# Will this change to a Trainium2 kernel pass its check?

The kernel runs 3 model parts in a row (switch, bloom560, glmedge) on the 8 cores of one Trainium2 chip. It is written with Tile and Bass and kept as a source tree under src/, which a build step joins into one file. The check builds it, runs it in the instruction-level simulator with the race detector on, and compares the outputs with a reference. The source before the change passes.

## The change

~~~diff
--- a/src/bloom560/attention.py
+++ b/src/bloom560/attention.py
@@ -32,18 +32,15 @@
     def sent(self, g, turned):
         out = self.k.a.mix2[64 * (g % 2) : 64 * (g % 2) + 64, :, 64 * (g // 2) : 64 * (g // 2) + 64]
         return out.rearrange("p s (b j) -> p b s j", b=2), turned.rearrange("p (b s j) -> p b s j", b=2, s=8)
-def attention(k, loads, biases):
+def attention(k, biases):
     k.dve.wait(k.nc.scalar, biases)
     k.dve.wait(k.nc.vector, biases)
     one, two = Projection(k, 0, (0, 1, 5, 7)), Projection(k, 1, (3, 1, 1, 3))
     one.project(K)
     one.project(Q)
     one.project(V)
-    def keys():
-        two.project(K, one.ticks[K])
-        k.pe.wait(k.nc.sync, k.pe.n)
-        loads()
     Attention(k, (one, two)).run({
-        1: one.turn, 3: keys, 4: lambda: two.project(Q), 5: lambda: two.project(V, two.ticks[K]), 6: lambda: two.turn(two.ticks[Q]),
+        1: one.turn, 3: lambda: two.project(K, one.ticks[K]), 4: lambda: two.project(Q),
+        5: lambda: two.project(V, two.ticks[K]), 6: lambda: two.turn(two.ticks[Q]),
     })
 
--- a/src/bloom560/outproj.py
+++ b/src/bloom560/outproj.py
@@ -17,7 +17,8 @@
     for lo, hi in HALVES:
         for r in range(8):
             last = nc.tensor.matmul(a.ps[:, lo:hi], a.got2[:, r, :], a.wo2[:, r, lo:hi], start=False, stop=r == 7, skip_group_check=True)
-        ticks.append(k.pe(last))
+            if r == 7 or not ticks:
+                ticks.append(k.pe(last))
     return ticks
 def norm(k, ticks):
     nc, a, pe, v, s, dve, act = k.nc, k.a, k.pe, k.nc.vector, k.nc.scalar, k.dve, k.act
--- a/src/bloom560/sections.py
+++ b/src/bloom560/sections.py
@@ -2,7 +2,7 @@
 from src.common.kernel import ACTF
 from src.common.norm import LN_EXP
 from src.common.order import finished, section
-from src.common.warm import touch, warm
+from src.common.warm import after, touch, warm
 from src.glmedge import front as glm_front
 from src.glmedge import load as glm_load
 from src.glmedge import mlp as glm_mlp
@@ -25,17 +25,19 @@
         pe="ps ident vrows wraw2 ba2 wext2 bx2 wqkv2 zall2_0 zall2_1 vt2 qa2 qb2 k2 p2 pt2 v2 nat2 zeros",
         act="ps zeros bias2 qa2 vt2 v2 s2 negm2 p2 pt2",
         dve="ps cols bias2 qb2 k2 alibi2 negm2 s2 pt2 rec2 nat2 mix2",
-        pool="strip3",
+        pool="strip3 zall2_1 seen",
     ):
         glm_front.constants(k)
-        def loads():
-            load.load_up(k, (2, 7))
-            load.load_row_biases(k)
-            load.load_down(k, range(4))
         touch(k, pe="wqkv2", act="qa2 vt2 v2 p2", dve="k2 qb2 s2 mix2")
         biases = prepare.biases(k)
         warm(k, 3, 8)
-        attention.attention(k, loads, biases)
+        after(k, k.nc.sync, "zall2_1")
+        load.load_up(k, (5, 6))
+        k.dve.wait(k.nc.sync, biases)
+        load.load_up(k, (2, 7))
+        load.load_row_biases(k)
+        load.load_down(k, range(5))
+        attention.attention(k, biases)
 def feed(k):
     nc = k.nc
     with section(
@@ -45,12 +47,12 @@
         dve="g3 g3f w3u",
     ):
         gain = glm_load.load_gain(k)
-        touch(k, pe="wo2 wu2_0 wu2_1 wu2_3 wu2_4 wu2_5 wu2_6 wd2_0 wd2_1", act="hid2", dve="z3 h3t")
+        touch(k, pe="wo2 wu2_0 wu2_3 wu2_5 wu2_6 wu2_2 wu2_7 wd2_0 wd2_1", act="hid2", dve="z3 h3t")
         outproj.begin(k)
         warm(k, 2, 3)
-        ticks = outproj.project(k)
-        k.pe.wait(nc.sync, ticks[0])
-        late = load.load_down(k, range(4, 8))
+        arrived, *ticks = outproj.project(k)
+        k.pe.wait(nc.sync, arrived)
+        late = load.load_down(k, range(5, 8))
         k.pe.wait(nc.sync, ticks[1])
         loaded = glm_load.load_gate_up(k) | {"g": gain}
         ready = outproj.norm(k, ticks)
--- a/src/common/constants.py
+++ b/src/common/constants.py
@@ -13,6 +13,7 @@
     ("ones", [128], BF),
     ("zeros", [512], BF),
     ("same16", [16], BF),
+    ("seen", [2], BF),
 )
 ALL = "ident flip below blocks ones zeros count pos16 counti"
 def build(k):
--- a/src/common/exchange.py
+++ b/src/common/exchange.py
@@ -31,8 +31,9 @@
     through_hbm = every is None
     every = k.nc.dram_tensor(f"{tile.display_name}_all", [8, 128, n], BF) if through_hbm else every
     rows = out[:, :].rearrange("(b r j) f -> b j r f", b=4, r=8)
-    sync.dma_start(out=rows[:, :, 0, :], in_=tile[:])
     def store(blocks):
+        if 0 in blocks:
+            sync.dma_start(out=rows[:, :, 0, :], in_=tile[:])
         for b in blocks:
             part = every[1:, 32 * b : 32 * b + 32, :].rearrange("r j f -> j r f") if through_hbm else every[32 * b : 32 * b + 32, 1:, :]
             sync.dma_start(out=rows[b, :, 1:, :], in_=part)
--- a/src/common/warm.py
+++ b/src/common/warm.py
@@ -12,4 +12,7 @@
             last = eng.activation(column(name), k.a.zeros[:, 0:1], ACTF.Copy) if eng is nc.scalar else eng.memset(column(name), 0.0)
         if names:
             c.wait(eng, c(last))
+def after(k, engine, name):
+    g = k.nc.gpsimd
+    k.pool.wait(engine, k.pool(g.tensor_copy(k.a.seen[0:1, 0:1], k.a.first_column(name)[0:1, :])))
 
--- a/src/glmedge/mlp.py
+++ b/src/glmedge/mlp.py
@@ -20,7 +20,7 @@
 def turn(k):
     nc, a, act = k.nc, k.a, k.act
     ticks = []
-    for half, bank in enumerate((2, 7)):
+    for half, bank in enumerate((5, 6)):
         out = a.bank(bank, dtype=BF)[:, 0:512]
         for t in range(4):
             last = nc.tensor.transpose(out[:, 128 * t : 128 * t + 128], a.x4n[:, 4 * half + t :: KT], a.ident[:])
@@ -36,7 +36,7 @@
             for m in range(first, first + n):
                 out = a.bank(3 + 2 * i + first // 4)[:, 128 * (m % 4) : 128 * (m % 4) + 128]
                 for t in range(KT):
-                    act.wait(nc.tensor, turned[t // 4])
+                    act.wait(nc.tensor, turned[i or t // 4])
                     last = nc.tensor.matmul(out, w[:, 0, t, 128 * m : 128 * m + 128], a.x4[:, t, :], start=t == 0, stop=t == KT - 1)
             tick = pe(last)
             pe.wait(v if i else s, tick)
@@ -47,10 +47,12 @@
                 act.wait(v, gate)
                 ticks.append(dve(v.tensor_tensor(hid[:, lo:hi], a.gate3[:, lo:hi], a.bank(5 + first // 4)[:, 0 : hi - lo], op=ALU.mult)))
     return ticks
+def residual(k):
+    a = k.a
+    for n in range(4):
+        k.nc.tensor.matmul(a.bank(BANKS[n]), a.own3[0:32, :], a.y1b[0:32, 512 * (n % 2) : 512 * (n % 2) + 512], start=True, stop=False)
 def down(k, hid):
     nc, a, pe = k.nc, k.a, k.pe
-    for n in range(4):
-        last = nc.tensor.matmul(a.bank(BANKS[n]), a.own3[0:32, :], a.y1b[0:32, 512 * (n % 2) : 512 * (n % 2) + 512], start=True, stop=False)
     for n in range(4):
         for m in range(FT):
             k.dve.wait(nc.tensor, hid[m // 4])
--- a/src/glmedge/sections.py
+++ b/src/glmedge/sections.py
@@ -10,7 +10,8 @@
     ):
         k.nc.scalar.preload_act_table_set("silu_and_others")
         touch(k, pe="w3g wd3 own3 y1b", act="x4 gate3 part3")
-        warm(k, 3, 14)
+        mlp.residual(k)
+        warm(k, 3, 8)
         turned = mlp.turn(k)
         k.pe.wait(k.nc.sync, k.pe.n)
         warm(k, 3, 3)
--- a/src/switch/experts.py
+++ b/src/switch/experts.py
@@ -34,7 +34,7 @@
         ticks.append(dve(v.tensor_tensor(a.hid1[:, m, 0:SLOTS], a.relu1[:, m % 2, :], out[:, 256 : 256 + SLOTS], op=ALU.mult)))
         next(aside, None)
     return ticks
-def down(k, hid, zeros):
+def down(k, hid, zeros, got):
     nc, a, pe = k.nc, k.a, k.pe
     k.pool.wait(nc.tensor, zeros)
     done = []
@@ -42,6 +42,8 @@
         first, second = a.bank(low)[:, 0 : hi - lo], a.bank(high)[:, 0 : hi - lo]
         for m in range(FT):
             k.dve.wait(nc.tensor, hid[m])
+            if lo == 0 and m % 4 == 0:
+                nc.tensor.wait_ge(*got[m // 4])
             last = nc.tensor.matmul(first, a.hid1[:, m, 0:128], a.w_e_down[:, m, lo:hi], start=m == 0, stop=m == FT - 1)
         pe.wait(nc.scalar, pe(last))
         done.append((k.act, k.act(nc.scalar.copy(a.eo[:, 0, lo:hi], first))))
--- a/src/switch/load.py
+++ b/src/switch/load.py
@@ -14,11 +14,10 @@
             k.stream.load(wo1, wo1[rows, h::2, :], w[head, :, :, :])
 def load_own_tokens(k):
     k.stream.load(k.a.xo, k.a.xo[:], src(k.ins["switch_x"], k.pid_s * (32 * D), (256 * D, 4), (D, 32), (1, D)))
-def load_expert(k):
-    for name, tile in (("gate", k.a.w_e_gate), ("up", k.a.w_e_up), ("down", k.a.w_e_down)):
-        order = "e (k p) f -> p (e k) f" if name == "down" else "e (p k) f -> p (e k) f"
-        w = k.ins[f"switch_w_{name}"][bass.ds(k.pid_s, 1), :, :].rearrange(order, p=128)
-        n = tile.shape[1] // 3
-        for i in range(3):
-            k.stream.load(tile, tile[:, n * i : n * i + n, :], w[:, n * i : n * i + n, :])
+def load_expert(k, name):
+    tile = getattr(k.a, f"w_e_{name}")
+    order = "e (k p) f -> p (e k) f" if name == "down" else "e (p k) f -> p (e k) f"
+    w = k.ins[f"switch_w_{name}"][bass.ds(k.pid_s, 1), :, :].rearrange(order, p=128)
+    n = tile.shape[1] // 3
+    return [k.stream.load(tile, tile[:, n * i : n * i + n, :], w[:, n * i : n * i + n, :]) for i in range(3)]
 
--- a/src/switch/outproj.py
+++ b/src/switch/outproj.py
@@ -12,7 +12,8 @@
     for lo, hi in WIDE:
         for r in range(8):
             last = nc.tensor.matmul(a.ps[:, lo:hi], a.got1[:, r, :], a.wo1[:, r, lo:hi], start=False, stop=r == 7)
-        ticks.append(k.pe(last))
+            if r == 7 or not ticks:
+                ticks.append(k.pe(last))
     return ticks
 def select(k, ticks):
     nc, a, pe, act, dve = k.nc, k.a, k.pe, k.act, k.dve
--- a/src/switch/sections.py
+++ b/src/switch/sections.py
@@ -31,12 +31,11 @@
         load.load_own_tokens(k)
         route.load_gates(k)
         columns.direct(k, a.gm1, "switch_g_m", 6)
-        load.load_expert(k)
+        load.load_expert(k, "gate")
+        load.load_expert(k, "up")
         bloom_load.load_qkv(k, left_out)
         bloom_load.load_vectors(k)
         columns.load_turned(k)
-        bloom_load.load_out_projection(k)
-        bloom_load.load_up(k, (0,))
         k.pool.wait(nc.tensor, ident)
         ready, last = {}, {}
         for i in range(4):
@@ -90,7 +89,10 @@
         k.dve(k.nc.vector.tensor_copy(a.gm1f[:], a.gm1[:]))
         outproj.begin(k)
         touch(k, pe="wo1", act="sent", dve="h1", bank=6)
-        outproj.select(k, outproj.project(k))
+        arrived, *ticks = outproj.project(k)
+        k.pe.wait(k.nc.sync, arrived)
+        bloom_load.load_up(k, (0, 1))
+        outproj.select(k, ticks)
         finished(k, k.act, "sent")
         finished(k, k.dve, "sent")
         route.turn(k, route.receiver(k))
@@ -109,10 +111,12 @@
         ready = experts.compaction(k)
         warm(k, 5, 3)
         k.pe.wait(nc.sync, k.pe.n)
-        bloom_load.load_up(k, (1, 3, 4, 5, 6))
+        got_down = load.load_expert(k, "down")
+        bloom_load.load_out_projection(k)
+        bloom_load.load_up(k, (3, 4))
         aside = prepare.alongside(k)
         hid = experts.gate_up(k, ready, aside)
         for _ in aside:
             pass
-        experts.expand(k, hid, experts.down(k, hid, tail))
+        experts.expand(k, hid, experts.down(k, hid, tail, got_down))
 
~~~

## Review

The diff moves some of the loads of the wu2 and wd2 tiles into other sections. Where are these tiles declared, placed, loaded and read across src, and which other tiles are named beside them?

~~~text
$ grep -rnE 'wu2|wd2|load_up|load_down|zall2_1|seen|w_e_down|load_expert' src
src/bloom560/sections.py:25:        pe="ps ident vrows wraw2 ba2 wext2 bx2 wqkv2 zall2_0 zall2_1 vt2 qa2 qb2 k2 p2 pt2 v2 nat2 zeros",
src/bloom560/sections.py:32:            load.load_up(k, (2, 7))
src/bloom560/sections.py:34:            load.load_down(k, range(4))
src/bloom560/sections.py:43:        pe="ps zeros ones brow2 ident y0b got2 wo2 z3 h3t hid2 y1b " + " ".join(f"wd2_{i}" for i in range(8)),
src/bloom560/sections.py:48:        touch(k, pe="wo2 wu2_0 wu2_1 wu2_3 wu2_4 wu2_5 wu2_6 wd2_0 wd2_1", act="hid2", dve="z3 h3t")
src/bloom560/sections.py:53:        late = load.load_down(k, range(4, 8))
src/bloom560/sections.py:60:        finished(k, k.pe, *(f"wu2_{i}" for i in range(8)))
src/bloom560/sections.py:62:        glm_load.load_down(k)
src/bloom560/mlp.py:16:                w = getattr(a, f"wu2_{t}")
src/bloom560/mlp.py:32:            w = getattr(a, f"wd2_{m // 4}")
src/bloom560/plan.py:3:    **{f"wd2_{c}": (WD2 + 8192 * c, [4, 1024], BF) for c in range(8)},
src/bloom560/plan.py:4:    **{f"wu2_{c}": (WU2 + 8192 * c, [4096], BF) for c in range(8)},
src/bloom560/plan.py:15:    **stack(A0 + 22_016, ("zall2_0", [8, 6, 64], BF), ("zall2_1", [8, 6, 64], BF), ("mix2", [8, 128], BF), ("got2", [8, 128], BF)),
src/bloom560/load.py:25:def load_up(k, chunks):
src/bloom560/load.py:28:        tile = getattr(k.a, f"wu2_{c}")
src/bloom560/load.py:30:def load_down(k, chunks):
src/bloom560/load.py:32:    tiles = {c: getattr(k.a, f"wd2_{c}") for c in chunks}
src/bloom560/qkv.py:10:        z = (a.zall2_1 if c else a.zall2_0)[:].rearrange("p r k (b j) -> p k b r j", b=2)
src/switch/experts.py:45:            last = nc.tensor.matmul(first, a.hid1[:, m, 0:128], a.w_e_down[:, m, lo:hi], start=m == 0, stop=m == FT - 1)
src/switch/experts.py:50:            last = nc.tensor.matmul(part, a.hid1[:, m, 128:192], a.w_e_down[:, m, lo:hi], start=m < 2, stop=m >= FT - 2)
src/switch/sections.py:34:        load.load_expert(k)
src/switch/sections.py:39:        bloom_load.load_up(k, (0,))
src/switch/sections.py:101:        pe="ps sent_in compact hc w_e_gate w_e_up hid1 w_e_down expand eo zeros",
src/switch/sections.py:112:        bloom_load.load_up(k, (1, 3, 4, 5, 6))
src/switch/plan.py:6:    **stack(E0, ("w_e_gate", [6, 1536], BF), ("w_e_up", [6, 1536], BF), ("w_e_down", [12, 768], BF), end=WU2),
src/switch/load.py:17:def load_expert(k):
src/switch/load.py:18:    for name, tile in (("gate", k.a.w_e_gate), ("up", k.a.w_e_up), ("down", k.a.w_e_down)):
src/schedule.py:19:        halves = enumerate((a.zall2_0, a.zall2_1))
src/common/order.py:5:        self.seen = {}
src/common/order.py:11:        if tick > self.seen.get(engine, 0):
src/common/order.py:13:            self.seen[engine] = tick
src/common/order.py:15:        self.n, self.seen = 0, {}
src/build.py:175:    def needs(a, b, seen):  # whether loading a needs b loaded first
src/build.py:176:        seen.add(a)
src/build.py:177:        return any(x == b or (x not in seen and needs(x, b, seen)) for x in LOADED[a].strong - {a})
src/glmedge/load.py:10:def load_down(k):
~~~

The result showed wu2_c and wd2_c placed at src/bloom560/plan.py lines 3 and 4 in steps of 8192 from WU2 and WD2, and the expert tiles stacked with end=WU2. Which other bloom560 tiles lie near these bases?

~~~text
$ cat -n src/bloom560/plan.py | sed -n '1,45p'
1	from src.common.arena import A0, BF, F32, W0, WD2, WO2, WQ2, WU2, stack
2	PLAN = {
3	    **{f"wd2_{c}": (WD2 + 8192 * c, [4, 1024], BF) for c in range(8)},
4	    **{f"wu2_{c}": (WU2 + 8192 * c, [4096], BF) for c in range(8)},
5	    **stack(WO2, ("wo2", [8, 1024], BF)),
6	    **stack(WQ2, ("wraw2", [3, 6, 128], BF), ("wqkv2", [6, 3, 128], BF), end=A0),
7	    **stack(WU2 + 16_384, ("wext2", [3, 6, 128], BF), end=WU2 + 21_504),
8	    **stack(W0 + 40_960, ("s2", [2, 1024], F32), ("p2", [2, 1024], BF), ("pt2", [2, 1024], BF), end=W0 + 57_344),
9	    **stack(W0 + 57_344, ("alibi2", [2, 1024], F32), end=WU2),
10	    **stack(
11	        A0,
12	        ("y0b", [768], BF), ("z2", [768], BF), ("z2t", [2, 6, 64], BF), ("qa2", [1024], BF), ("qb2", [1024], BF), ("k2", [1024], BF),
13	        ("vt2", [1024], BF), ("v2", [8, 2, 65], BF), ("nat2", [4, 64], BF), end=A0 + 22_016,
14	    ),
15	    **stack(A0 + 22_016, ("zall2_0", [8, 6, 64], BF), ("zall2_1", [8, 6, 64], BF), ("mix2", [8, 128], BF), ("got2", [8, 128], BF)),
16	    **stack(A0 + 22_016, ("hid2", [32, 128], BF), ("h3t", [8, 128], BF), ("z3", [1024], BF)),
17	    **stack(A0 + 38_944, ("y1b", [1024], BF), ("brow2", [2, 1024], BF), end=A0 + 45_088),
18	    **stack(
19	        A0 + 47_136,
20	        ("slope2", [2], BF), ("ga2", [6], BF), ("ba2", [6], BF), ("gx2", [6], BF), ("bx2", [6], BF), ("ga2f", [6], F32), ("gx2f", [6], F32),
21	        ("gm2", [8], BF), ("bm2", [8], BF), ("gm2f", [8], F32), ("bm2f", [8], F32), ("negm2", [16], F32), ("rec2", [8], F32), ("bias2", [4], F32), ("st2", [4, 6], F32), ("mv2", [2], F32), ("shift2", [1], F32), end=A0 + 48_160,
22	    ),
23	}
~~~

The lines showed wext2 inside wu2_2, s2, p2, pt2 and alibi2 below WU2, and zall2_0, zall2_1, hid2, h3t and z3 from A0+22016; the base values are not in them. What are the bases in the arena, and which plan lines of the other parts place tiles on the same bytes?

~~~text
$ grep -rnE '\b(A0|W0|WD2|WO2|WQ2|WU2|E0|G0|W1|WO1|WQ1)\b|stack\(|_PLAN|, BF\)|end=' src
src/bloom560/plan.py:1:from src.common.arena import A0, BF, F32, W0, WD2, WO2, WQ2, WU2, stack
src/bloom560/plan.py:3:    **{f"wd2_{c}": (WD2 + 8192 * c, [4, 1024], BF) for c in range(8)},
src/bloom560/plan.py:4:    **{f"wu2_{c}": (WU2 + 8192 * c, [4096], BF) for c in range(8)},
src/bloom560/plan.py:5:    **stack(WO2, ("wo2", [8, 1024], BF)),
src/bloom560/plan.py:6:    **stack(WQ2, ("wraw2", [3, 6, 128], BF), ("wqkv2", [6, 3, 128], BF), end=A0),
src/bloom560/plan.py:7:    **stack(WU2 + 16_384, ("wext2", [3, 6, 128], BF), end=WU2 + 21_504),
src/bloom560/plan.py:8:    **stack(W0 + 40_960, ("s2", [2, 1024], F32), ("p2", [2, 1024], BF), ("pt2", [2, 1024], BF), end=W0 + 57_344),
src/bloom560/plan.py:9:    **stack(W0 + 57_344, ("alibi2", [2, 1024], F32), end=WU2),
src/bloom560/plan.py:10:    **stack(
src/bloom560/plan.py:11:        A0,
src/bloom560/plan.py:12:        ("y0b", [768], BF), ("z2", [768], BF), ("z2t", [2, 6, 64], BF), ("qa2", [1024], BF), ("qb2", [1024], BF), ("k2", [1024], BF),
src/bloom560/plan.py:13:        ("vt2", [1024], BF), ("v2", [8, 2, 65], BF), ("nat2", [4, 64], BF), end=A0 + 22_016,
src/bloom560/plan.py:15:    **stack(A0 + 22_016, ("zall2_0", [8, 6, 64], BF), ("zall2_1", [8, 6, 64], BF), ("mix2", [8, 128], BF), ("got2", [8, 128], BF)),
src/bloom560/plan.py:16:    **stack(A0 + 22_016, ("hid2", [32, 128], BF), ("h3t", [8, 128], BF), ("z3", [1024], BF)),
src/bloom560/plan.py:17:    **stack(A0 + 38_944, ("y1b", [1024], BF), ("brow2", [2, 1024], BF), end=A0 + 45_088),
src/bloom560/plan.py:18:    **stack(
src/bloom560/plan.py:19:        A0 + 47_136,
src/bloom560/plan.py:20:        ("slope2", [2], BF), ("ga2", [6], BF), ("ba2", [6], BF), ("gx2", [6], BF), ("bx2", [6], BF), ("ga2f", [6], F32), ("gx2f", [6], F32),
src/bloom560/plan.py:21:        ("gm2", [8], BF), ("bm2", [8], BF), ("gm2f", [8], F32), ("bm2f", [8], F32), ("negm2", [16], F32), ("rec2", [8], F32), ("bias2", [4], F32), ("st2", [4, 6], F32), ("mv2", [2], F32), ("shift2", [1], F32), end=A0 + 48_160,
src/switch/plan.py:1:from src.common.arena import A0, BF, F32, I32, WD2, WU2, stack
src/switch/plan.py:3:E0 = WD2
src/switch/plan.py:4:N0 = WU2 + 37_376
src/switch/plan.py:6:    **stack(E0, ("w_e_gate", [6, 1536], BF), ("w_e_up", [6, 1536], BF), ("w_e_down", [12, 768], BF), end=WU2),
src/switch/plan.py:7:    **stack(N0, ("w_raw", [3, 6, 192], BF), ("w_qkv", [6, 3, 128], BF), ("wo1", [8, 768], BF), end=WU2 + 65_536),
src/switch/plan.py:8:    **stack(WU2 + 28_672, ("xo", [768], BF)),
src/switch/plan.py:9:    **stack(WU2 + 30_720, ("bias_a", [1920], BF), ("bias_b", [1408], BF), end=N0),
src/switch/plan.py:10:    **stack(A0, ("x1all", [8, 768], BF), ("h1t", [6, 1024], BF)),
src/switch/plan.py:11:    **stack(WU2 + 24_576, ("rb1", [1024], F32)),
src/switch/plan.py:12:    **stack(A0, ("s1", [2, 1024], F32), ("p1", [2, 1024], BF), ("pt1", [2, 1024], BF), ("nat1", [4, 64], BF)),
src/switch/plan.py:13:    **stack(A0 + 24_576, ("qa1", [1024], BF), ("k1", [1024], BF), ("v1", [8, 2, 65], BF), ("qb1", [512], BF), ("mix1", [8, 128], BF), ("got1", [8, 128], BF)),
src/switch/plan.py:14:    **stack(
src/switch/plan.py:15:        A0 + 35_872,
src/switch/plan.py:16:        ("sel", [2, 128], BF), ("comb", [2, 128], BF), ("compact", [2, 256], BF), ("expand", [2, 2, 128], BF),
src/switch/plan.py:17:        ("sent_in", [2, 768], BF), ("back_in", [2, 768], BF),
src/switch/plan.py:19:    **stack(WU2 + 21_504, ("junk_v", [768], BF), ("junk_s", [768], BF)),
src/switch/plan.py:20:    **stack(
src/switch/plan.py:21:        A0,
src/switch/plan.py:22:        ("h1", [768], BF), ("sent", [2, 768], BF), ("hc", [6, SLOTS], BF), ("hid1", [12, 192], BF), ("eo", [2, 768], BF),
src/switch/plan.py:23:        ("back", [2, 768], BF), ("relu1", [2, SLOTS], F32), end=A0 + 22_016,
src/switch/plan.py:25:    **stack(
(78 lines in all)
~~~

The plan lines showed E0 equal to WD2, so the expert weights share bytes with wd2_c, and wext2 and the switch row tiles share bytes with wu2_c; the base values were not shown. An earlier line had src/schedule.py line 19 name zall2_1. Which part sends and receives there, and what orders the exchange that the diff alters?

~~~text
$ cat -n src/schedule.py | sed -n '1,60p'
1	from src.bloom560 import sections as bloom
2	from src.common.exchange import blocks_to_rank0, exchange, on_rank0, rows_to_rank0
3	from src.glmedge import sections as glm
4	from src.switch import sections as switch
5	from src.switch.fallback import fallback, read_flag
6	HEADS, ROWS = "R p S t -> S p R t", "R (S j) a f -> S (R j) a f"
7	def run(k):
8	    a = k.a
9	    with k.tc.manual_schedule():
10	        switch.attend(k)
11	        exchange(k, [(a.got1[:], a.mix1[:])], rearrange=HEADS)
12	        switch.dispatch(k)
13	        exchange(k, [(a.sent_in[:], a.sent[:])], rearrange=ROWS, sizes=dict(j=16))
14	        flag = read_flag(k)
15	        switch.expert(k)
16	        exchange(k, [(a.back_in[:], a.back[:])], rearrange=ROWS, sizes=dict(j=16))
17	        fallback(k, flag)
18	        bloom.begin(k)
19	        halves = enumerate((a.zall2_0, a.zall2_1))
20	        exchange(k, [(out[:].rearrange("p r k t -> p r (k t)"), a.z2t[:, c, :, :].rearrange("p k t -> p (k t)")) for c, out in halves], repeat="R p f -> S p R f")
21	        bloom.attend(k)
22	        exchange(k, [(a.got2[:], a.mix2[:])], rearrange=HEADS)
23	        store_y0 = rows_to_rank0(k, a.y0b, None, k.outs[0])
24	        bloom.feed(k)
25	        exchange(k, [(a.x4n[:], a.z4[1:32:2, :])], repeat="R j f -> S (R j) f")
26	        store_y1 = rows_to_rank0(k, a.y1b, a.y1all, k.outs[1])
27	        glm.feed(k)
28	        on_rank0(k, lambda: (store_y0(range(4)), store_y1(range(2))))
29	        exchange(k, [(a.parts3[:], a.part3[:])], rearrange="R (S j) f -> S (R j) f", sizes=dict(j=16))
30	        glm.finish(k)
31	        on_rank0(k, lambda: store_y1(range(2, 4)))
32	        blocks_to_rank0(k, a.y2b, a.y2all, k.outs[2])
~~~

The plan lines left open who releases a tile and when a section begins; the diff adds the names zall2_1 and seen to a section's pool list, and the sections import finished and section from src/common/order.py. How do section and finished there order a tile's reuse?

~~~text
$ cat -n src/common/order.py | sed -n '1,60p'
1	from contextlib import contextmanager
2	class Counter:
3	    def __init__(self, tc, name, engine):
4	        self.sem, self.engine, self.n = tc.alloc_semaphore(name), engine, 0
5	        self.seen = {}
6	    def __call__(self, ins, by=1):
7	        ins.then_inc(self.sem, by)
8	        self.n += by
9	        return self.n
10	    def wait(self, engine, tick):
11	        if tick > self.seen.get(engine, 0):
12	            engine.wait_ge(self.sem, tick)
13	            self.seen[engine] = tick
14	    def reset(self):
15	        self.n, self.seen = 0, {}
16	def finished(k, counter, *names):
17	    k.early.setdefault((counter.sem, counter.n), []).extend(getattr(k.a, x)[:] for x in names)
18	@contextmanager
19	def section(k, name, **uses):
20	    counters = dict(pe=k.pe, act=k.act, dve=k.dve, pool=k.pool)
21	    for c in counters.values():
22	        c.reset()
23	    k.stream.reset()
24	    k.early, done = {}, {}
25	    with k.tc.tile_critical(name=name, done=done):
26	        yield
27	        for which, names in uses.items():
28	            c = counters[which]
29	            assert c.n, (name, which)
30	            done.setdefault((c.sem, c.n), []).extend(getattr(k.a, x)[:] for x in names.split())
31	        for key, tensors in (*k.early.items(), *k.stream.done.items()):
32	            done.setdefault(key, []).extend(tensors)
~~~

Lines 23 and 28 of src/schedule.py show store_y0 called after glm.feed, so the own-rows store of y0b moves there; order.py showed releases set by section lists. y0b lies at A0 per bloom560/plan.py line 12. Does the plan of glmedge, whose feed runs before, place a tile on those bytes?

~~~text
$ cat -n src/glmedge/plan.py | sed -n '1,40p'
1	from src.common.arena import A0, BF, F32, WO2, WU2, stack
2	PLAN = {
3	    **stack(WO2, ("w3g", [2, 8, 768], BF), ("w3u", [2, 8, 768], BF), end=A0 + 22_016),
4	    **stack(WU2, ("wd3", [6, 2048], BF)),
5	    **stack(A0 + 22_016, ("part3", [2048], BF), ("parts3", [2048], BF)),
6	    **stack(A0 + 22_016, ("z4", [1024], BF)),
7	    **stack(WU2 + 24_576, ("y2all", [2048], BF), ("y1all", [8, 1024], BF), ("y2b", [2048], BF)),
8	    **stack(A0 + 30_208, ("hid3", [6, 128], BF), ("gate3", [768], F32), ("x4", [8, 128], BF), ("junk3", [512], BF), end=A0 + 38_400),
9	    **stack(A0 + 45_088, ("x4n", [1024], BF)),
10	    **stack(
11	        A0 + 38_400,
12	        ("own3", [128], BF), ("r3", [2], F32), ("g3", [2, 8], BF), ("g3f", [2, 8], F32),
13	        end=A0 + 38_944,
14	    ),
15	    **stack(A0 + 48_160, ("strip3", [240], BF)),
16	}
~~~

Lines 3 of glmedge/plan.py place w3g and w3u, 24576 bytes each, ending at A0+22016, so w3u spans A0-2560 to A0+22016 and covers y0b at A0 to A0+1536. The diff shows load_gate_up called in bloom's feed. Does load_gate_up fill those bytes of w3u before glm.feed?

~~~text
$ cat -n src/glmedge/load.py | sed -n '1,40p'
1	def load_gain(k):
2	    st, a, g = k.stream, k.a, k.ins["glmedge_g_m"]
3	    return [st.load(a.g3, a.g3[:, h, :], g[1024 * h : 1024 * h + 1024].rearrange("(p k) -> p k", p=128)) for h in range(2)]
4	def load_gate_up(k):
5	    st, a, got = k.stream, k.a, {}
6	    for name, tile in (("gate", a.w3g), ("up", a.w3u)):
7	        w = k.ins[f"glmedge_w_{name}"][:, :].rearrange("(h p k) f -> h p k f", h=2, p=128)
8	        got[name] = [st.load(tile, tile[:, h, :, :], w[h, :, :, :]) for h in range(2)]
9	    return got
10	def load_down(k):
11	    w = k.ins["glmedge_w_down"][:, :].rearrange("(k p) f -> p k f", p=128)
12	    for i in range(0, 6, 2):
13	        k.stream.load(k.a.wd3, k.a.wd3[:, i : i + 2, :], w[:, i : i + 2, :])
~~~

Lines 4 to 9 of glmedge/load.py fill both halves of w3u, so on every one of the partitions the bytes from A0 to A0+1536, where y0b lies, are overwritten. How does rows_to_rank0 in src/common/exchange.py use y0b: what is read at the call and what inside store?

~~~text
$ cat -n src/common/exchange.py | sed -n '1,60p'
1	from concourse import mybir
2	from concourse.replica_groups import get_cc_xor_peer_info
3	from src.common.arena import BF
4	from src.common.kernel import CORES
5	def exchange(k, parts, **pattern):
6	    sent = k.nc.gpsimd.remote_dma_broadcast_local_sem_inc * len(parts)
7	    with k.tc.collective(replica_groups=CORES, shared_outs=[out for out, _ in parts], sems=len(parts) + 1) as cc:
8	        for (out, in_), sem in zip(parts, cc.sems):
9	            inc = cc.remote_dma_broadcast_einops(out, in_, remote_sem=sem, local_sem=cc.sems[-1], **pattern)
10	            cc.wait_inc(sem, inc, acquire=[out])
11	        cc.wait_inc(cc.sems[-1], sent, acquire_for_writing=[in_ for _, in_ in parts], block_collective=True)
12	def on_rank0(k, work):
13	    for arm in k.tc.SwitchCoreId([mybir.EngineType.SP], n=128):
14	        if arm.logical % 8 == 0:
15	            work()
16	def to_rank0(k, part, every, place):
17	    tc = k.tc
18	    with tc.collective(replica_groups=CORES, shared_outs=[every], sems=1, stream=part.tensor.name) as cc:
19	        for arm in tc.SwitchCoreId([mybir.EngineType.Pool], n=128):
20	            rank = arm.logical % 8
21	            if rank:
22	                peer = get_cc_xor_peer_info(arm.logical, rank, node_id_4=arm.node_id_4)
23	                route = dict(pid=peer.peer_pid, routing_id=peer.peer_routing_id, dma_engine_mask=peer.peer_dma_mask)
24	                cc.remote_dma(place(rank), part, remote_sem=cc.sems[0], **route)
25	                continue
26	            cc.wait_entry_barrier(synchronizes=[])
27	            masks = [get_cc_xor_peer_info(arm.logical ^ r, r, node_id_4=arm.node_id_4).peer_dma_mask for r in range(1, 8)]
28	            cc.wait_inc(cc.sems[0], sum(mask.bit_count() for mask in masks), acquire=[every])
29	def rows_to_rank0(k, tile, every, out):
30	    sync, n = k.nc.sync, tile.shape[1]
31	    through_hbm = every is None
32	    every = k.nc.dram_tensor(f"{tile.display_name}_all", [8, 128, n], BF) if through_hbm else every
33	    rows = out[:, :].rearrange("(b r j) f -> b j r f", b=4, r=8)
34	    sync.dma_start(out=rows[:, :, 0, :], in_=tile[:])
35	    def store(blocks):
36	        for b in blocks:
37	            part = every[1:, 32 * b : 32 * b + 32, :].rearrange("r j f -> j r f") if through_hbm else every[32 * b : 32 * b + 32, 1:, :]
38	            sync.dma_start(out=rows[b, :, 1:, :], in_=part)
39	    to_rank0(k, tile[:], every[:, :, :], (lambda rank: every[rank, :, :]) if through_hbm else (lambda rank: every[:, rank, :]))
40	    return store
41	def blocks_to_rank0(k, tile, every, out):
42	    k.nc.sync.dma_start(out=out[0:16, :], in_=tile[0:16, :])
43	    to_rank0(k, tile[0:16, :], every[:, :], lambda rank: every[16 * rank : 16 * rank + 16, :])
44	    on_rank0(k, lambda: k.nc.sync.dma_start(out=out[16:, :], in_=every[16:, :]))
~~~

Line 34 of exchange.py read y0b at the call; with the diff that DMA sits in store, which schedule.py line 28 runs after glm.feed, while w3u overwrites the bytes earlier. How are the arena's tiles allocated: with slots that Tile tracks, or at fixed addresses?

~~~text
$ grep -rnE 'arena|Arena|alloc|tile_pool|overlap|\.release|def first_column|def stack|W0 =|WD2|__getattr__' src/common
src/common/arena.py:5:W0 = 0
src/common/arena.py:6:WD2, WU2, WO2, WQ2 = 0, 65_536, 131_072, 147_456
src/common/arena.py:14:class Arena:
src/common/arena.py:17:        nc.alloc_sbuf_tensor("arena", [128, BYTES], mybir.dt.uint8)
src/common/arena.py:24:                setattr(self, name, nc.alloc_sbuf_tensor_at(name, [128, *free], dtype, offset=base + offset))
src/common/arena.py:25:        self.ps = nc.alloc_psum_tensor("ps", [128, 4096], F32)
src/common/arena.py:26:    def first_column(self, name):
src/common/arena.py:34:def stack(base, *items, end=BYTES):
src/common/stream.py:5:        self.ring = [tc.alloc_semaphore(f"load{i}") for i in range(RING)]
src/common/order.py:4:        self.sem, self.engine, self.n = tc.alloc_semaphore(name), engine, 0
src/common/constants.py:1:from src.common.arena import BF, C0, F32, stack
src/common/columns.py:1:from src.common.arena import BF
src/common/exchange.py:3:from src.common.arena import BF
src/common/softmax.py:1:from src.common.arena import BF
src/common/kernel.py:8:    def __init__(self, tc, ins, outs, arena):
src/common/kernel.py:9:        self.tc, self.nc, self.ins, self.outs, self.a = tc, tc.nc, ins, outs, arena
~~~

Among the lines found are src/common/arena.py lines 6, 24 and 34: tensors are put at a fixed offset with alloc_sbuf_tensor_at, so two of them can share bytes, and WO2 is 131072. What is A0, does stack count upward from its base, and does w3u cover y0b in absolute bytes?

~~~text
$ cat -n src/common/arena.py | sed -n '1,48p'
1	from concourse import mybir
2	BF, F32, I32 = mybir.dt.bfloat16, mybir.dt.float32, mybir.dt.int32
3	SIZE = {BF: 2, F32: 4, I32: 4}
4	BYTES = 210_944
5	W0 = 0
6	WD2, WU2, WO2, WQ2 = 0, 65_536, 131_072, 147_456
7	A0 = 158_208
8	C0 = 206_848
9	def nbytes(free, dtype):
10	    n = SIZE[dtype]
11	    for x in free:
12	        n *= x
13	    return n
14	class Arena:
15	    def __init__(self, tc, *plans):
16	        nc = tc.nc
17	        nc.alloc_sbuf_tensor("arena", [128, BYTES], mybir.dt.uint8)
18	        base = nc.sbuf_base - BYTES
19	        self.plan = {}
20	        for plan in plans:
21	            for name, (offset, free, dtype) in plan.items():
22	                assert name not in self.plan and offset % 32 == 0 and offset + nbytes(free, dtype) <= BYTES, name
23	                self.plan[name] = (offset, free, dtype)
24	                setattr(self, name, nc.alloc_sbuf_tensor_at(name, [128, *free], dtype, offset=base + offset))
25	        self.ps = nc.alloc_psum_tensor("ps", [128, 4096], F32)
26	    def first_column(self, name):
27	        column = getattr(self, name)[:]
28	        while len(column.shape) > 2:
29	            column = column[:, 0]
30	        return column[:, 0:1]
31	    def bank(self, b, n=1, dtype=F32):
32	        view = self.ps[:, 512 * b : 512 * (b + n)]
33	        return view if dtype == F32 else view.bitcast(dtype)
34	def stack(base, *items, end=BYTES):
35	    plan, at = {}, base
36	    for name, free, dtype in items:
37	        plan[name] = (at, free, dtype)
38	        at += -(-nbytes(free, dtype) // 32) * 32
39	    assert at <= end, (items[-1][0], at, end)
40	    return plan
~~~

The lines answered: A0 is 158208 and stack counts upward, so w3u spans 155648 to 180224 and contains y0b at 158208 to 159744. The late read of y0b then meets bytes of w3u. Does the library, beside alloc_sbuf_tensor_at, reject a read of bytes now written by another tensor, or does it return the data?

~~~text
$ grep -rnE 'alloc_sbuf_tensor_at|[Uu]ninit|another tensor|different tensor|other tensor|last writer|[Ss]tale|overwritten|clobber|never written|unwritten' lib/concourse
(library or docs, not printed)
~~~

The lines did not show whether a read of another tensor's bytes is rejected; they showed an uninitialized-read option at lib/concourse/timeline_sim.py line 176, default true. What do the lines on uninitialized reads or ownership in lib/concourse say about bytes rewritten through a second tensor?

~~~text
$ grep -rnE 'uninitialized.read|uninitialized_reads|[Rr]eads? uninit|owner tensor|wrong tensor|tensor_owner|def alloc_sbuf_tensor_at|alias.*(tensor|SBUF)|[Rr]ead.*(written|owned) (by|through)|shadow' lib/concourse
(library or docs, not printed)
~~~

The lines did not settle how a rewritten alias is reported; they showed a shadow_memory attribute at lib/concourse/tile_rust.pyi line 474, unexplained, and no printed rule on ownership. The overlap and order for y0b are settled by printed lines; other hazards stay open. Does the check report a read of y0b after w3u took its bytes?

## Verdict

1. The change moves own-rows DMA of rows_to_rank0 into store, moves expert and bloom weight loads, and changes several waits and PSUM banks.

2. Before, src/common/exchange.py line 34 read y0b when src/schedule.py line 23 ran, ahead of bloom.feed. Now store_y0 reads it at schedule.py line 28, after bloom.feed (24) and glm.feed (27).

3. A0 is 158208 (arena.py line 7), so y0b, [768] BF, spans 158208 to 159744. WO2 is 131072; w3g takes 24576 bytes, so w3u spans 155648 to 180224 (glmedge/plan.py line 3) and contains y0b. The diff's context shows bloom's feed calling load_gate_up, and glmedge/load.py lines 4 to 9 fill both halves of w3u. Tensors sit at fixed addresses (arena.py line 24), so nothing postpones the overwrite until the store.

4. This risk weighs most: the late DMA reads bytes that belong to w3u. An ordering wait cannot restore y0b. A bad read is the likely report; wrong values on output 0 is the alternative, since no printed line shows the reporting rule.

5. x4: waiting on turned[1] covers turned[0] if both ticks come from the act counter in order; turn's code was not read in full. Open: the banks in BANKS, the stream semaphores behind got_down, the readers of wext2 behind the biases tick, and the sync queue waiting for zall2_1. Each weighs less than step 4.

Forecast: bad read.

## The check

~~~text
tile_stack_switch_bloom560_glmedge.py: 40 modules, 1566 lines
E   concourse.bass_interp.WorkerFailure: Worker process crashed during simulation: 1 (exit code 1)
E   Worker 1 raised RuntimeError: Attempt to read data for sbuf tensor timed_kernel/y0b_204 (id: 117) accessed memory that's potentially conflicting with
E     - timed_kernel/w3u_240 (debug: Some(OpDebugInfo(OpDebugInfoData { op_name: None, tensorizer_id: None, filename: Some("tile_stack_switch_bloom560_glmedge.py"), lineno: Some(27), bass_funcname: Some("common_arena__Arena.__init__"), kernel_name: Some("test_tile_stack_switch_bloom560_glmedge:timed_kernel"), 
E    [len(self.mem_ids) = 170]
E   caused by RuntimeError: in instruction I-3570: OpDebugInfo(OpDebugInfoData { op_name: None, tensorizer_id: None, filename: Some("tile_stack_switch_bloom560_glmedge.py"), lineno: Some(161), bass_funcname: Some("common_exchange__rows_to_rank0.<locals>.store"), kernel_name: Some("test_tile_stack_switch_bloom560_glmedge:timed_kernel"), 
1 failed
~~~

## Finding the cause

The check answered the open question: it reports the y0b read in store as conflicting with w3u. The printed lines name one worker. Which other workers, tensors, instructions or race names does the complete check.log carry?

~~~text
$ grep -rnE 'Worker [0-9]+ raised|conflicting|caused by|timed_kernel/|Race|uninit|Deadlock|deadlock|I-[0-9]+' check.log
17:RuntimeError: in instruction I-3570: OpDebugInfo(OpDebugInfoData { op_name: None, tensorizer_id: None, filename: Some("tile_stack_switch_bloom560_glmedge.py"), lineno: Some(161), bass_funcname: Some("common_exchange__rows_to_rank0.<locals>.store"), kernel_name: Some("test_tile_stac
33:RuntimeError: Attempt to read data for sbuf tensor timed_kernel/y0b_204 (id: 117) accessed memory that's potentially conflicting with
50:E   Worker 1 raised RuntimeError: Attempt to read data for sbuf tensor timed_kernel/y0b_204 (id: 117) accessed memory that's potentially conflicting with
51:E     - timed_kernel/w3u_240 (debug: Some(OpDebugInfo(OpDebugInfoData { op_name: None, tensorizer_id: None, filename: Some("tile_stack_switch_bloom560_glmedge.py"), lineno: Some(27), bass_funcname: Some("common_arena__Arena.__init__"), kernel_name: Some("test_tile_stack_switch_bloo
53:E   caused by RuntimeError: in instruction I-3570: OpDebugInfo(OpDebugInfoData { op_name: None, tensorizer_id: None, filename: Some("tile_stack_switch_bloom560_glmedge.py"), lineno: Some(161), bass_funcname: Some("common_exchange__rows_to_rank0.<locals>.store"), kernel_name: Some("
~~~

The output named y0b, w3u and store, the closure of rows_to_rank0 in exchange.py. The order of loads in bloom's feed decides when w3u is written. Which lines of src/bloom560/sections.py, now the changed version, run load_gate_up, and after which waits and releases of y0b?

~~~text
$ cat -n src/bloom560/sections.py | sed -n '18,75p'
18	        k.act.wait(k.nc.scalar, k.act(k.nc.scalar.activation(k.a.y0b[:, 767:768], k.a.zeros[:, 0:1], ACTF.Copy)))
19	        front.norm(k, *combine.combine(k))
20	        finished(k, k.dve, "z2t", "ps")
21	        prepare.pad(k)
22	def attend(k):
23	    with section(
24	        k, "bloom_attention",
25	        pe="ps ident vrows wraw2 ba2 wext2 bx2 wqkv2 zall2_0 zall2_1 vt2 qa2 qb2 k2 p2 pt2 v2 nat2 zeros",
26	        act="ps zeros bias2 qa2 vt2 v2 s2 negm2 p2 pt2",
27	        dve="ps cols bias2 qb2 k2 alibi2 negm2 s2 pt2 rec2 nat2 mix2",
28	        pool="strip3 zall2_1 seen",
29	    ):
30	        glm_front.constants(k)
31	        touch(k, pe="wqkv2", act="qa2 vt2 v2 p2", dve="k2 qb2 s2 mix2")
32	        biases = prepare.biases(k)
33	        warm(k, 3, 8)
34	        after(k, k.nc.sync, "zall2_1")
35	        load.load_up(k, (5, 6))
36	        k.dve.wait(k.nc.sync, biases)
37	        load.load_up(k, (2, 7))
38	        load.load_row_biases(k)
39	        load.load_down(k, range(5))
40	        attention.attention(k, biases)
41	def feed(k):
42	    nc = k.nc
43	    with section(
44	        k, "bloom_mlp",
45	        pe="ps zeros ones brow2 ident y0b got2 wo2 z3 h3t hid2 y1b " + " ".join(f"wd2_{i}" for i in range(8)),
46	        act="ps zeros mv2 shift2 z3 h3t gm2f bm2f hid2 cols r3",
47	        dve="g3 g3f w3u",
48	    ):
49	        gain = glm_load.load_gain(k)
50	        touch(k, pe="wo2 wu2_0 wu2_3 wu2_5 wu2_6 wu2_2 wu2_7 wd2_0 wd2_1", act="hid2", dve="z3 h3t")
51	        outproj.begin(k)
52	        warm(k, 2, 3)
53	        arrived, *ticks = outproj.project(k)
54	        k.pe.wait(nc.sync, arrived)
55	        late = load.load_down(k, range(5, 8))
56	        k.pe.wait(nc.sync, ticks[1])
57	        loaded = glm_load.load_gate_up(k) | {"g": gain}
58	        ready = outproj.norm(k, ticks)
59	        glm_front.own_rows(k)
60	        finished(k, k.dve, "own3")
61	        gelu = mlp.up(k, ready)
62	        finished(k, k.pe, *(f"wu2_{i}" for i in range(8)))
63	        k.pe.wait(nc.sync, k.pe.n)
64	        glm_load.load_down(k)
65	        nc.scalar.preload_act_table_set(LN_EXP)
66	        glm_mlp.fold(k, loaded, "gate", range(8))
67	        done = mlp.down(k, gelu, late)
68	        glm_front.scale(k, *glm_front.round_rows(k, done))
69	        finished(k, k.dve, *"ps st2 mv2 shift2 z3 h3t gm2f bm2f junk3 r3 strip3 w3g z4".split())
70	        glm_mlp.fold(k, loaded, "up", range(8))
~~~

The log carries one worker, one tensor pair and no race name. Feed starts load_gate_up after ticks[1], as lines 56 and 57 show. Its touch on line 50 names wu2_0, 3, 5, 6, 2 and 7 but not wu2_1 and wu2_4. How does load_up group the chunks?

~~~text
$ cat -n src/bloom560/load.py | sed -n '1,50p'
1	from src.common import columns
2	from src.common.kernel import src
3	def load_qkv(k, zeros):
4	    st, a, ins = k.stream, k.a, k.ins
5	    k.pool.wait(k.nc.sync, zeros)
6	    for i, name in enumerate("qkv"):
7	        w = ins[f"bloom560_w_{name}"]
8	        st.load(a.wraw2, a.wraw2[:, i, :, :], w[0:768, :].rearrange("(p k) c -> p k c", p=128))
9	        st.load(a.wext2, a.wext2[0:42, i, :, :], w[768:1020, :].rearrange("(p k) c -> p k c", p=42))
10	        st.load(a.wext2, a.wext2[42:43, i, 0:4, :], w[1020:1024, :].rearrange("(p k) c -> p k c", p=1))
11	    for ext, name in ((a.gx2, "bloom560_g_a"), (a.bx2, "bloom560_b_a")):
12	        columns.direct(k, ext, name, 6, first=768, rows=42)
13	        st.load(ext, ext[42:43, 0:4], ins[name][1020:1024].rearrange("(p k) -> p k", p=1))
14	def load_vectors(k):
15	    st, a, ins = k.stream, k.a, k.ins
16	    for tile, name in ((a.ga2, "bloom560_g_a"), (a.ba2, "bloom560_b_a")):
17	        columns.direct(k, tile, name, 6)
18	    for tile, name in ((a.gm2, "bloom560_g_m"), (a.bm2, "bloom560_b_m")):
19	        columns.direct(k, tile, name, 8)
20	    st.load(a.slope2, a.slope2[:], src(ins["bloom560_slope"], 0, (0, 128), (1, 2)))
21	def load_out_projection(k):
22	    w = k.ins["bloom560_w_o"][:, :].rearrange("(k p) c -> p k c", p=128)
23	    for i in range(0, 8, 4):
24	        k.stream.load(k.a.wo2, k.a.wo2[:, i : i + 4, :], w[:, i : i + 4, :])
25	def load_up(k, chunks):
26	    w = k.ins["bloom560_w_up"][:, :].rearrange("(p k) f -> p k f", p=128)
27	    for c in chunks:
28	        tile = getattr(k.a, f"wu2_{c}")
29	        k.stream.load(tile, tile[:], w[:, c, :])
30	def load_down(k, chunks):
31	    w = k.ins["bloom560_w_down"][:, :].rearrange("(c k p) f -> c p k f", p=128, k=4)
32	    tiles = {c: getattr(k.a, f"wd2_{c}") for c in chunks}
33	    return {c: k.stream.load(tile, tile[:], w[c, :, :, :]) for c, tile in tiles.items()}
34	def load_row_biases(k):
35	    for i, name in enumerate(("b_o", "b_down")):
36	        k.stream.load(k.a.brow2, k.a.brow2[0:1, i, :], k.ins[f"bloom560_{name}"][:].unsqueeze(0))
~~~

The load functions call k.stream.load, and earlier lines placed the stream in src/common/stream.py with a ring of semaphores named load. How does a load choose its semaphore there, and what do reset and done record, which decides both the w3u write order and the wait_ge on got_down?

~~~text
$ cat -n src/common/stream.py | sed -n '1,40p'
1	RING = 16
2	class Stream:
3	    def __init__(self, tc):
4	        self.queue = tc.nc.sync
5	        self.ring = [tc.alloc_semaphore(f"load{i}") for i in range(RING)]
6	        self.next, self.counts, self.done = 0, [0] * RING, {}
7	    def reset(self):
8	        self.counts, self.done = [0] * RING, {}
9	    def load(self, tensor, out, in_):
10	        i = self.next
11	        self.next = (i + 1) % RING
12	        sem = self.ring[i]
13	        if self.counts[i]:
14	            self.queue.wait_ge(sem, self.counts[i])
15	        self.queue.dma_start(out=out, in_=in_).then_inc(sem, 16)
16	        self.counts[i] += 16
17	        self.done.setdefault((sem, self.counts[i]), []).append(tensor[:])
18	        return sem, self.counts[i]
19	def landed(engine, *tickets):
20	    for sem, count in tickets:
21	        engine.wait_ge(sem, count)
~~~

The stream lines gave one semaphore per load in a ring of 16, with a wait before reuse inside a section, and the old touch list also left wu2_2, wu2_7 and wd2_2 unnamed. The PSUM banks of glmedge remained open. Which banks does BANKS name, and do turn, gate_up and the warm matmuls write any of them after residual?

~~~text
$ cat -n src/glmedge/mlp.py | sed -n '1,75p'
1	from src.common.arena import BF
2	from src.common.kernel import ACTF, ALU
3	from src.glmedge.config import FT, KT
4	BANKS = (0, 1, 2, 7)
5	def fold(k, loaded, name, tiles):
6	    a, v, dve = k.a, k.nc.vector, k.dve
7	    if "g" in loaded:
8	        for ticket in loaded.pop("g"):
9	            v.wait_ge(*ticket)
10	        dve.wait(v, dve(v.tensor_copy(a.g3f[:], a.g3[:])))
11	    for ticket in loaded.pop(name, ()):
12	        v.wait_ge(*ticket)
13	    w = a.w3g if name == "gate" else a.w3u
14	    for t in tiles:
15	        last = v.tensor_scalar_mul(w[:, 0, t, :], w[:, 0, t, :], a.g3f[:, 0, t : t + 1])
16	    dve.wait(v, dve(last))
17	    for t in tiles:
18	        last = v.scalar_tensor_tensor(w[:, 0, t, :], w[:, 1, t, :], a.g3f[:, 1, t : t + 1], w[:, 0, t, :], op0=ALU.mult, op1=ALU.add)
19	    dve(last)
20	def turn(k):
21	    nc, a, act = k.nc, k.a, k.act
22	    ticks = []
23	    for half, bank in enumerate((5, 6)):
24	        out = a.bank(bank, dtype=BF)[:, 0:512]
25	        for t in range(4):
26	            last = nc.tensor.transpose(out[:, 128 * t : 128 * t + 128], a.x4n[:, 4 * half + t :: KT], a.ident[:])
27	        k.pe.wait(nc.scalar, k.pe(last))
28	        ticks.append(act(nc.scalar.copy(a.x4[:, 4 * half : 4 * half + 4, :], out.rearrange("p (k r) -> p k r", k=4))))
29	    return ticks
30	def gate_up(k, turned):
31	    nc, a, pe, v, s, dve, act = k.nc, k.a, k.pe, k.nc.vector, k.nc.scalar, k.dve, k.act
32	    hid = a.hid3[:].rearrange("p m t -> p (m t)")
33	    ticks = []
34	    for i, w in enumerate((a.w3g, a.w3u)):
35	        for first, n in ((0, 4), (4, 2)):
36	            for m in range(first, first + n):
37	                out = a.bank(3 + 2 * i + first // 4)[:, 128 * (m % 4) : 128 * (m % 4) + 128]
38	                for t in range(KT):
39	                    act.wait(nc.tensor, turned[i or t // 4])
40	                    last = nc.tensor.matmul(out, w[:, 0, t, 128 * m : 128 * m + 128], a.x4[:, t, :], start=t == 0, stop=t == KT - 1)
41	            tick = pe(last)
42	            pe.wait(v if i else s, tick)
43	            lo, hi = 128 * first, 128 * (first + n)
44	            if i == 0:
45	                gate = act(s.activation(a.gate3[:, lo:hi], a.bank(3 + first // 4)[:, 0 : hi - lo], ACTF.Silu))
46	            else:
47	                act.wait(v, gate)
48	                ticks.append(dve(v.tensor_tensor(hid[:, lo:hi], a.gate3[:, lo:hi], a.bank(5 + first // 4)[:, 0 : hi - lo], op=ALU.mult)))
49	    return ticks
50	def residual(k):
51	    a = k.a
52	    for n in range(4):
53	        k.nc.tensor.matmul(a.bank(BANKS[n]), a.own3[0:32, :], a.y1b[0:32, 512 * (n % 2) : 512 * (n % 2) + 512], start=True, stop=False)
54	def down(k, hid):
55	    nc, a, pe = k.nc, k.a, k.pe
56	    for n in range(4):
57	        for m in range(FT):
58	            k.dve.wait(nc.tensor, hid[m // 4])
59	            last = nc.tensor.matmul(a.bank(BANKS[n]), a.hid3[:, m, :], a.wd3[:, m, 512 * n : 512 * n + 512], start=False, stop=m == FT - 1)
60	        eng, c, copy = (nc.vector, k.dve, nc.vector.tensor_copy) if n % 2 else (nc.scalar, k.act, nc.scalar.copy)
61	        pe.wait(eng, pe(last))
62	        c(copy(a.part3[:, 512 * n : 512 * n + 512], a.bank(BANKS[n])))
63	def add_up(k):
64	    nc, a, pe = k.nc, k.a, k.pe
65	    for n in range(4):
66	        cols, out = slice(512 * n, 512 * n + 512), a.bank(BANKS[n])[0:16, :]
67	        tick = pe(nc.tensor.matmul(out, a.same16[:], a.parts3[:, cols], start=True, stop=True))
68	        eng, c, copy = (nc.vector, k.dve, nc.vector.tensor_copy) if n % 2 else (nc.scalar, k.act, nc.scalar.copy)
69	        pe.wait(eng, tick)
70	        c(copy(a.y2b[0:16, cols], out))
71	    return tick
~~~

The deferred y1b store shares the helper, so its safe lifetime decides whether only the y0b read must return to the call site. Which tiles does glm.feed in src/glmedge/sections.py name and write before schedule.py line 28 runs the stores?

~~~text
$ cat -n src/glmedge/sections.py | sed -n '1,50p'
1	from src.common.order import section
2	from src.common.warm import touch, warm
3	from src.glmedge import mlp
4	def feed(k):
5	    with section(
6	        k, "glm_mlp",
7	        pe="ps w3g w3u x4n x4 own3 y1b hid3 wd3 zeros ident",
8	        act="ps zeros gate3 part3 x4",
9	        dve="ps gate3 hid3 part3",
10	    ):
11	        k.nc.scalar.preload_act_table_set("silu_and_others")
12	        touch(k, pe="w3g wd3 own3 y1b", act="x4 gate3 part3")
13	        mlp.residual(k)
14	        warm(k, 3, 8)
15	        turned = mlp.turn(k)
16	        k.pe.wait(k.nc.sync, k.pe.n)
17	        warm(k, 3, 3)
18	        mlp.down(k, mlp.gate_up(k, turned))
19	def finish(k):
20	    with section(k, "glm_sum", pe="ps same16 parts3 zeros", act="ps zeros y2b", dve="ps y2b"):
21	        touch(k, pe="same16", act="y2b")
22	        warm(k, 3, 12)
23	        k.pe.wait(k.nc.sync, mlp.add_up(k))
~~~

The lines put the residual in banks 0, 1, 2 and 7 and the writes of turn, gate_up and the warm matmuls after it in 3 to 6, while down adds to the residual's own banks; its section writes none of y1b, placed at A0+38944, so only y0b needs its early read. Does keeping the y1b store late and returning the y0b store to its former place pass?

The message names a read of y0b in rows_to_rank0's store that meets bytes last written through w3u. The arena puts y0b at 158208 to 159744, inside w3u at 155648 to 180224. In bloom's feed, src/bloom560/sections.py line 57 calls load_gate_up, and src/glmedge/load.py lines 4 to 9 fill w3u; fold lines 15 and 18 of src/glmedge/mlp.py rewrite part of it. Only afterwards does src/schedule.py line 28 run store_y0(range(4)). The change in src/common/exchange.py moved the DMA of the own rows from rows_to_rank0 itself, which line 23 runs ahead of bloom.feed, into store, so that the read of y0b comes after the overwrite. The rows of the other cores go through the HBM tensor and are not affected.

~~~diff
--- a/src/common/exchange.py
+++ b/src/common/exchange.py
@@ -31,8 +31,10 @@
     through_hbm = every is None
     every = k.nc.dram_tensor(f"{tile.display_name}_all", [8, 128, n], BF) if through_hbm else every
     rows = out[:, :].rearrange("(b r j) f -> b j r f", b=4, r=8)
+    if through_hbm:
+        sync.dma_start(out=rows[:, :, 0, :], in_=tile[:])
     def store(blocks):
-        if 0 in blocks:
+        if 0 in blocks and not through_hbm:
             sync.dma_start(out=rows[:, :, 0, :], in_=tile[:])
         for b in blocks:
             part = every[1:, 32 * b : 32 * b + 32, :].rearrange("r j f -> j r f") if through_hbm else every[32 * b : 32 * b + 32, 1:, :]
~~~

The check likely passes: y0b is stored ahead of bloom.feed as in the source before the change, and the y1b store stays late, where no printed plan line of bloom560 or glmedge places another tile on its bytes. A second fault that the first crash hid, likely in the moved loads, remains possible.

~~~text
tile_stack_switch_bloom560_glmedge.py: 40 modules, 1568 lines
Relative error of output 0 in the simulator: 4.050e-03
Relative error of output 1 in the simulator: 6.743e-03
Relative error of output 2 in the simulator: 7.995e-03
1 passed
~~~

The fix was run again with one part left out at a time (lines of the changed kernel):
- src/common/exchange.py:34: needed; without it: E   AssertionError: relative error 3.533294e-01 > 2e-2 in output 0
- src/common/exchange.py:35: needed; without it: E   concourse.bass_interp.WorkerFailure: Worker process crashed during simulation: 1 (exit code 1)

## Why

The change to rows_to_rank0 in src/common/exchange.py moved the own-rows DMA, which reads y0b, into store. src/schedule.py calls store_y0 on line 28, after bloom.feed and glm.feed. By then load_gate_up, called in bloom.feed, has filled w3u, whose bytes 155648 to 180224 contain y0b at 158208 to 159744. The failing run named y0b, w3u and store. With the y0b DMA back at the call and the y1b DMA left in store, the check passed. Without the restored early DMA, output 0 missed its tolerance; without the guard that keeps y0b out of the late DMA, a worker crashed.

In the source before the change and in the version that passed, y0b's own-rows DMA was issued ahead of bloom.feed's load into w3u; issued after it, the read failed.

Read before the verdict: src/bloom560/plan.py:1-45, src/schedule.py:1-60, src/common/order.py:1-60, src/glmedge/plan.py:1-40, src/glmedge/load.py:1-40, src/common/exchange.py:1-60, src/common/arena.py:1-48.
